# Will this change to a Trainium2 kernel pass its check?

The kernel runs 4 model parts in a row (aimv2, gmlpb, mamba370, rnnt) on the 8 cores of one Trainium2 chip. It is written with Tile and Bass and kept as a source tree under src/, which a build step joins into one file. The check builds it, runs it in the instruction-level simulator with the race detector on, and compares the outputs with a reference. The source before the change passes.

## The change

~~~diff
--- a/src/aimv2/mlp.py
+++ b/src/aimv2/mlp.py
@@ -1,11 +1,14 @@
 from concourse import bass
 from src.aimv2.config import DK, HT, LOADS
 from src.common.env import ACT, ALU
-from src.common.tables import EXP_TANH, LOG_EXP, use
+from src.common.tables import EXP_TANH, LOG_EXP, WITH_TANH, use
 N = 96
 COLS = 128 * HT
+C_UNITS = (0, 2, 0, 1, 1, 3, 0, 1, 1, 2, 0)
 def silu_times(env, out, tmp, gate, up):
     nc = env.nc
+    if env.act_table not in WITH_TANH:
+        use(env, EXP_TANH)
     nc.scalar.activation(out=tmp, in_=gate, func=ACT.Tanh, scale=0.5)
     nc.vector.scalar_tensor_tensor(out=tmp, in0=tmp, scalar=1.0, in1=gate, op0=ALU.add, op1=ALU.mult)
     nc.vector.scalar_tensor_tensor(out=out, in0=tmp, scalar=0.5, in1=up, op0=ALU.mult, op1=ALU.mult)
@@ -33,12 +36,13 @@
             for j in range(2):
                 for k in range(DK):
                     nc.tensor.matmul(ps[:, j], w[:, j, k, 128 * i : 128 * i + 128], h2[:, :, k, :], start=k == 0, stop=k == DK - 1)
-            env.background("c", 0 if m == 0 else 2 if m + 1 == HT else 1)
+            env.background("c", C_UNITS[m])
             silu_times(env, self.hid[:, m], env.tile("act_ab")[:], ps[:, 0], ps[:, 1])
         use(env, LOG_EXP)
         steps = self.project(0, (2, 3))
-        for _ in range(3):
+        for _ in range(5):
             next(steps)
+        env.background("c", 3)
         env.background("rest", 2)
         next(steps)
         return self.y0T
@@ -48,9 +52,8 @@
         for m in range(HT):
             for d in range(4):
                 nc.tensor.matmul(accs[d // 2][:, d % 2], self.down[half][:, m, 128 * d : 128 * d + 128], self.hid[:, m], start=m == 0 and d % 2 == 0, stop=m == HT - 1 and d % 2 == 1)
-            if m == HT // 2:
+            if m % 3 == 2 or m == HT - 1:
                 yield
-        yield
         mine, theirs, got = env.tile(f"part_own{half}"), env.tile(f"part_peer{half}"), env.exchange.tiles[f"part_got{half}"]
         for j, acc in enumerate(accs):
             cut = slice(2 * j, 2 * j + 2)
--- a/src/aimv2/mlp_tp.py
+++ b/src/aimv2/mlp_tp.py
@@ -9,13 +9,14 @@
 class MlpTp:
     def __init__(self, env):
         self.env = env
-    def load(self):
-        env, ins = self.env, self.env.ins
-        self.w, self.w_dn = env.tile("w_guC"), env.tile("w_dnC")
-        cols = bass.ds(env.pid * TP, TP)
+    def load_up(self):
+        env, ins, cols = self.env, self.env.ins, bass.ds(self.env.pid * TP, TP)
+        self.w = env.tile("w_guC")
         env.stream.weights(self.w, *((self.w[:, j], ins[f"aimv2_w_{key}"][:, cols].rearrange("(k p) h -> p k h", p=128)) for j, key in enumerate(("gate", "up"))))
+    def load_down(self):
+        env, self.w_dn = self.env, self.env.tile("w_dnC")
         for m, (h0, n) in enumerate(TP_TILES):
-            env.stream.load(self.w_dn[:n, m, :], ins["aimv2_w_down"][bass.ds(env.pid * TP + h0, n), :])
+            env.stream.load(self.w_dn[:n, m, :], env.ins["aimv2_w_down"][bass.ds(env.pid * TP + h0, n), :])
     def run(self, x2, h2):
         env, nc = self.env, self.env.nc
         (back,), all_h2 = env.boxes, env.exchange.tiles["h2_c_all"]
@@ -23,7 +24,7 @@
         yield
         hid = env.tile("hid_c")
         for m, (h0, n) in enumerate(TP_TILES):
-            ps = [env.bank(b, [128, CORES, C]) for b in (4, 5)]
+            ps = [env.bank(b, [128, CORES, C]) for b in ((4, 5) if m else (6, 7))]
             for j in range(2):
                 for k in range(DK):
                     nc.tensor.matmul(ps[j][:n], self.w[:, j, k, h0 : h0 + n], all_h2[:, :, k, :], start=k == 0, stop=k == DK - 1)
--- a/src/aimv2/oproj.py
+++ b/src/aimv2/oproj.py
@@ -1,6 +1,6 @@
 from src.aimv2.config import D, DK, HEADS, PARTS
 from src.common.env import ACT, ALU
-from src.common.norms import rsqrt
+from src.common.norms import rsqrt, rsqrt_slow
 HALF = DK // 2
 def products(env, part, w_o, got, banks):
     n = PARTS[part][0]
@@ -15,17 +15,20 @@
     nc, n = env.nc, PARTS[part][0]
     x2, xg, sq, rs = (env.tile(f"{k}_{part}") for k in ("x2", "xg", "sq", "rs"))
     h2 = env.exchange.tiles["h2_ab"] if part == "ab" else env.tile("h2_c")
-    total, cuts = env.bank(bank, [128, n]), [slice(HALF * j, HALF * j + HALF) for j in range(2)]
+    cuts = [slice(HALF * j, HALF * j + HALF) for j in range(2)]
     for cut, ps in zip(cuts, products):
         nc.vector.tensor_tensor(out=x2[:, cut], in0=ps[:], in1=xT[:, cut], op=ALU.add)
         nc.scalar.activation(out=sq[:, cut], in_=x2[:, cut], func=ACT.Square)
         for d in range(cut.start, cut.stop):
             nc.vector.tensor_scalar(out=xg[:, d, :], in0=x2[:, d, :], scalar1=vec.col("g_m", d), scalar2=None, op0=ALU.mult)
+    yield
+    total = env.bank(bank, [128, n])
     for d in range(DK):
         nc.tensor.matmul(total[:], env.consts.ones[:], sq[:, d, :], start=d == 0, stop=d == DK - 1)
-    rsqrt(env, rs[:], total[:], 1.0 / D)
+    (rsqrt if part == "ab" else rsqrt_slow)(env, rs[:], total[:], 1.0 / D)
+    yield
     own = h2[:, 0] if part == "ab" else h2[:]
     for cut in cuts:
         last = nc.vector.tensor_tensor(out=own[:, cut], in0=xg[:, cut], in1=rs[:].unsqueeze(1).to_broadcast([128, HALF, n]), op=ALU.mult)
-    return x2, h2, last
+    yield x2, h2, last
 
--- a/src/aimv2/plan.py
+++ b/src/aimv2/plan.py
@@ -23,11 +23,11 @@
         "w_dn1": Buf([128, HT, 512], BF16, "a_mlp", "a_down"),
         "hid_ab": Buf([128, HT, 2, 96], BF16, "a_mlp", "a_down"),
         "act_ab": Buf([128, 2, 96], F32, "a_mlp", "a_mlp2", 3),
-        "w_guC": Buf([128, 2, DK, 352], BF16, "g_in", "r_mlp"),
+        "w_guC": Buf([128, 2, DK, 352], BF16, "a_down", "r_mlp"),
         "w_dnC": Buf([128, 3, 1024], BF16, "g_in", "end"),
         "h2_c_all": Buf([128, 8, DK, 64], BF16, "start", "r_mlp"),
-        "act_c": Buf([128, 512], F32, "g_spat", "end", 2),
-        "hid_c": Buf([128, 3, 512], BF16, "g_spat", "end"),
+        "act_c": Buf([128, 512], F32, "g_in", "end", 2),
+        "hid_c": Buf([128, 3, 512], BF16, "g_in", "end"),
         "part_c": Buf([128, 8, DK, 64], BF16, "m_mix", "end"),
         "sums_c": Buf([128, 8, DK, 64], BF16, "m_out", "end"),
     }
--- a/src/aimv2/stages.py
+++ b/src/aimv2/stages.py
@@ -43,7 +43,7 @@
         self.vec.turn(4)
     def cross(self):
         env = self.env
-        self.x2, self.h2, sent = normed(env, "ab", products(env, "ab", self.w_o, self.got, (0, 1)), self.xT["ab"], self.vec, 2)
+        *_, (self.x2, self.h2, sent) = normed(env, "ab", products(env, "ab", self.w_o, self.got, (0, 1)), self.xT["ab"], self.vec, 2)
         env.exchange.swap(self.h2[:, 1], self.h2[:, 0])
         env.stream.hold(sent)
         self.mlp.load_down(1)
@@ -68,9 +68,10 @@
         for half in products(env, "c", self.w_o, got, (6, 7)):
             ps.append(half)
             yield
-        x2, h2, _ = normed(env, "c", ps, self.xT["c"], self.vec, 4)
-        yield
-        yield from self.tp.run(x2, h2)
+        for step in normed(env, "c", ps, self.xT["c"], self.vec, 6):
+            if step is None:
+                yield
+        yield from self.tp.run(*step[:2])
         for half in range(2):
             send(env, "c", rows(env, "c", self.tp.y0T, half, 5), half)
             yield
--- a/src/common/consts.py
+++ b/src/common/consts.py
@@ -8,7 +8,7 @@
     "pick": Buf([128, 4, 128], BF16, "start", LAST),
     "mean": Buf([128, 128], BF16, "start", LAST),
     "tri": Buf([128, 512], BF16, "start", LAST),
-    "causal": Buf([128, 128], F32, "start", LAST),
+    "after": Buf([128, 128], BF16, "start", LAST),
     "half": Buf([128, 2], F32, "start", LAST),
     "eps": Buf([128, 1], F32, "start", LAST),
 }
@@ -20,7 +20,7 @@
         nc.vector.memset(self.eps[:], 1e-05)
         self.half = env.tile("half")
         nc.vector.memset(self.half[:], -0.5)
-        self.ident, self.ones, self.tri, self.causal = (env.tile(n) for n in ("ident", "ones", "tri", "causal"))
+        self.ident, self.ones, self.tri, self.after = (env.tile(n) for n in ("ident", "ones", "tri", "after"))
         nc.gpsimd.memset(one[:], 1.0)
         nc.gpsimd.affine_select(out=self.ident[:], in_=one[:, :128], pattern=[[-1, 128]], compare_op=ALU.is_equal, fill=0.0, base=0, channel_multiplier=1)
         nc.gpsimd.affine_select(out=self.tri[:], in_=one[:], pattern=[[1, 512]], compare_op=ALU.is_ge, fill=0.0, base=0, channel_multiplier=-1)
@@ -29,6 +29,5 @@
         nc.gpsimd.tensor_scalar(out=self.mean[:], in0=one[:, :128], scalar1=1.0 / 512, scalar2=None, op0=ALU.mult)
         self.pick = env.tile("pick")
         nc.gpsimd.affine_select(out=self.pick[:], in_=one[:].rearrange("p (j m) -> p j m", j=4), pattern=[[-32, 4], [0, 128]], compare_op=ALU.is_equal, fill=0.0, base=0, channel_multiplier=1)
-        nc.gpsimd.memset(self.causal[:], 0.0)
-        nc.gpsimd.affine_select(out=self.causal[:], in_=self.causal[:], pattern=[[1, 128]], compare_op=ALU.is_ge, fill=-1e30, base=0, channel_multiplier=-1)
+        nc.gpsimd.affine_select(out=self.after[:], in_=one[:, :128], pattern=[[-1, 128]], compare_op=ALU.is_gt, fill=0.0, base=0, channel_multiplier=1)
 
--- a/src/common/norms.py
+++ b/src/common/norms.py
@@ -8,6 +8,9 @@
     n = in_.shape[0]
     env.nc.vector.tensor_scalar(out=out, in0=in_, scalar1=scale, scalar2=1e-05, op0=ALU.mult, op1=ALU.add)
     env.nc.gpsimd.tensor_tensor(out=out, in0=out, in1=env.consts.half[:n, : out.shape[1]], op=ALU.pow)
+def rsqrt_slow(env, out, in_, scale):
+    env.nc.vector.tensor_scalar(out=out, in0=in_, scalar1=scale, scalar2=1e-05, op0=ALU.mult, op1=ALU.add)
+    env.nc.gpsimd.tensor_tensor(out=out, in0=out, in1=env.consts.half[:, :1].to_broadcast(list(out.shape)), op=ALU.pow)
 def rms_scale(env, ps, sq, rs, x, nk, size):
     nc = env.nc
     nc.scalar.activation(out=sq, in_=x, func=ACT.Square)
--- a/src/common/tables.py
+++ b/src/common/tables.py
@@ -1,5 +1,6 @@
 LOG_EXP, EXP_TANH = "natural_log_exp_and_others", "exp_and_others"
 GELU, SILU, SIGMOID = "gelu_apprx_tanh_and_others", "silu_and_others", "sigmoid_and_others"
+WITH_TANH = (EXP_TANH, GELU, SILU, SIGMOID)
 def use(env, name):
     if getattr(env, "act_table", None) != name:
         env.act_table = name
--- a/src/gmlpb/spatial.py
+++ b/src/gmlpb/spatial.py
@@ -9,6 +9,6 @@
         add_row(env, ps[:].rearrange("p c n -> p (c n)"), prm.short, cut, 0, start=True, stop=False)
         for r in range(CORES):
             nc.tensor.matmul(ps[:], side[:, r, P * h : P * h + P], prm.w_posT[:, r, cut], start=False, stop=r == CORES - 1)
-        nc.scalar.copy(out=mixed[:, :, h, at : at + n], in_=ps[:])
-    return mixed
+        sent = nc.scalar.copy(out=mixed[:, :, h, at : at + n], in_=ps[:])
+    return mixed, sent
 
--- a/src/gmlpb/stages.py
+++ b/src/gmlpb/stages.py
@@ -14,7 +14,8 @@
         env, nc, vec = self.env, self.env.nc, self.prm.vec
         h, tmp = env.tile("g_h"), [env.tile(f"g_ln_{n}") for n in ("c", "sq", "rs")]
         for step, _ in enumerate(layer_norm(env, env.banks([0, 1]), h[:], env.y0T[:, :DK, :], tmp, DK, D)):
-            env.background("c", step)
+            env.background("rest", 1)
+            env.background("c", 1 - step)
         for k in range(DK):
             g, b = vec.col("g_a", k), vec.col("b_a", k)
             if k % 2:
@@ -22,6 +23,7 @@
             else:
                 nc.vector.tensor_scalar(out=h[:, k, :], in0=h[:, k, :], scalar1=g, scalar2=b, op0=ALU.mult, op1=ALU.add)
         use(env, GELU)
+        env.background("c", 2)
         self.h = h
     def project(self, first_rows):
         env = self.env
@@ -33,14 +35,15 @@
         env.background("rest", 1)
         gate_half(env, self.prm, self.h, self.u, 0, CT // 2, (2, 3))
         first_rows()
-        env.background("c", 2)
+        env.background("c", 3)
     def spatial(self):
         env = self.env
-        mixed = spatial(env, self.prm, self.side)
+        mixed, sent = spatial(env, self.prm, self.side)
         env.exchange.broadcast(self.got[:].rearrange("p (r h) n -> p r h n", r=CORES), mixed[:], rearrange="R p S h n -> S p R h n")
-        env.background("c", 1)
+        env.stream.hold(sent)
         gate_half(env, self.prm, self.h, self.u, CT // 2, CT, (0, 1, 2))
         env.background("rest", 1)
+        env.background("c", 3)
     def finish(self):
         self.env.y1 = out_proj(self.env, self.prm, self.u, self.got)
     def emit(self):
--- a/src/mamba370/decay.py
+++ b/src/mamba370/decay.py
@@ -12,9 +12,18 @@
             for a in range(b + 1):
                 nc.tensor.matmul(ps[:, b, :], tri[:, 128 * (b - a) : 128 * (b - a) + 128], self.da[:, a, :], start=a == 0, stop=a == b)
         nc.vector.tensor_scalar(out=self.minus_run[:], in0=ps[:], scalar1=-1.0, scalar2=None, op0=ALU.mult)
-    def along(self, h, bank):
-        nc, ps = self.env.nc, self.env.bank(bank, [128, T])
+    def later(self):
+        env, shape = self.env, [128, TILES, 128]
+        self.after = env.tile("m_after")
+        for h in range(MYH):
+            env.nc.vector.tensor_tensor(out=self.after[:, h], in0=env.consts.after[:].unsqueeze(1).to_broadcast(shape), in1=self.da[:, :, h : h + 1].to_broadcast(shape), op=ALU.mult)
+    def exponents(self, h, banks):
+        nc, tri, rest = self.env.nc, self.env.consts.tri, T - 128
+        near, far = (self.env.bank(b, [128, n]) for b, n in zip(banks, (T, rest)))
         for a in range(TILES):
-            nc.tensor.matmul(ps[:, 128 * a :], self.da[:, a, h : h + 1].to_broadcast([128, 128]), self.env.consts.tri[:, : T - 128 * a], start=a == 0, stop=a == TILES - 1)
-        return ps
+            nc.tensor.matmul(near[:, 128 * a : 128 * a + 128], self.after[:, h, a, :], tri[:, :128], start=True, stop=True)
+        for a in range(TILES):
+            at, n = (0, rest) if a == 0 else (128 * (a - 1), T - 128 * a)
+            nc.tensor.matmul(far[:, at:], self.da[:, a, h : h + 1].to_broadcast([128, 128]), tri[:, T - n :] if a == 0 else tri[:, :n], start=a == 0, stop=a == TILES - 1)
+        return near, far
 
--- a/src/mamba370/mix.py
+++ b/src/mamba370/mix.py
@@ -8,35 +8,31 @@
         self.env, self.prm, self.proj, self.decay = env, prm, proj, decay
         self.ut = proj.u[:, :, 3:]
         self.send, self.cb, self.vdt = (env.tile(f"m_{n}") for n in ("send", "cb", "vdt"))
-        self.run, self.arg, self.link = {}, {}, {}
+        self.exps, self.link = {}, {}
     def pairs(self):
-        nc, ut, cb = self.env.nc, self.ut, self.cb
+        nc, ut, cb, tri = self.env.nc, self.ut, self.cb, self.env.consts.tri
         for b in range(TILES):
             ps, n = self.env.bank(6 + b % 2, [128, T]), T - 128 * b
             nc.tensor.matmul(ps[:, :n], ut[:, 2, 128 * b : 128 * b + 128], ut[:, 3, 128 * b :], start=True, stop=True)
-            nc.vector.tensor_copy(out=cb[:, 128 * b : 128 * b + 128], in_=ps[:, :128])
+            nc.vector.tensor_tensor(out=cb[:, 128 * b : 128 * b + 128], in0=ps[:, :128], in1=tri[:, :128], op=ALU.mult)
             if b in REST:
                 at, w = REST[b]
                 nc.vector.tensor_copy(out=cb[:, at : at + w], in_=ps[:, 128:n])
     def values(self):
         nc = self.env.nc
         for b in range(TILES):
-            ps = self.env.bank(6 + b % 2, [128, 2, 128], BF16)
+            ps = self.env.bank(b % 2, [128, 2, 128], BF16)
             for c in range(2):
                 nc.tensor.transpose(out=ps[:, c, :], in_=self.ut[:, c, 128 * b : 128 * b + 128], identity=self.env.consts.ident[:])
             dt = self.proj.dt[:, b, :].unsqueeze(2).to_broadcast([128, MYH, E])
             nc.vector.tensor_tensor(out=self.vdt[:, b].rearrange("p (h e) -> p h e", e=E), in0=ps[:].rearrange("p c (h e) -> p (c h) e", e=E), in1=dt, op=ALU.mult)
-    def masked(self, h, bank):
-        env, nc = self.env, self.env.nc
-        self.run[h], self.arg[h] = self.decay.along(h, bank), env.tile("m_arg")
-        for b in range(TILES):
-            cut = slice(128 * b, 128 * b + 128)
-            nc.vector.scalar_tensor_tensor(out=self.arg[h][:, cut], in0=self.run[h][:, cut], scalar=self.decay.minus_run[:, b, h : h + 1], in1=env.consts.causal[:], op0=ALU.add, op1=ALU.add)
+    def exponents(self, h):
+        self.exps[h] = self.decay.exponents(h, (2, 3) if h % 2 == 0 else (6, 7))
     def fade(self, h):
-        nc, fade = self.env.nc, self.env.tile("m_fade")
-        nc.scalar.activation(out=fade[:, :T], in_=self.arg[h][:], func=ACT.Exp)
+        nc, fade, (near, far) = self.env.nc, self.env.tile("m_fade"), self.exps[h]
+        nc.scalar.activation(out=fade[:, :T], in_=near[:], func=ACT.Exp)
         for b, (at, n) in REST.items():
-            nc.scalar.activation(out=fade[:, at : at + n], in_=self.run[h][:, T - n :], func=ACT.Exp, bias=self.decay.minus_run[:, b, h : h + 1])
+            nc.scalar.activation(out=fade[:, at : at + n], in_=far[:, T - 128 - n :], func=ACT.Exp, bias=self.decay.minus_run[:, b, h : h + 1])
         self.link[h] = fade
     def product(self, h, rows):
         nc, fade = self.env.nc, self.link[h]
@@ -51,16 +47,17 @@
         env, nc = self.env, self.env.nc
         accs = [env.bank(c, [128, T]) for c in range(2)]
         use(env, EXP_TANH)
-        self.fade(0)
+        for h in range(2):
+            self.fade(h)
         for c in range(2):
             nc.tensor.matmul(accs[c][:], self.prm.skip[:, c, :], self.ut[:, c, :], start=True, stop=False)
         for h in range(MYH):
-            if h + 1 < MYH:
-                self.fade(h + 1)
             if h + 2 < MYH:
-                self.masked(h + 2, 2 + h % 2)
-            env.background("c", 2 if h else 3)
+                self.exponents(h + 2)
             self.product(h, accs[h // 2][E * (h % 2) : E * (h % 2) + E])
+            if h + 2 < MYH:
+                self.fade(h + 2)
+                env.background("w_o", 1)
             if h % 2:
                 c = h // 2
                 for out, view in zip(seq_views(self.send[:, :, c]), ("seq", "rest")):
--- a/src/mamba370/norm_in.py
+++ b/src/mamba370/norm_in.py
@@ -12,6 +12,5 @@
     ps, hT, dims = env.bank(1, [128, DK, A], BF16), env.tile("m_h"), h[:].rearrange("t (p k) -> t k p", k=DK)
     for k in range(DK):
         nc.tensor.transpose(out=ps[:, k, :], in_=dims[:, k, :], identity=env.consts.ident[:A, :A])
-    nc.vector.tensor_copy(out=hT[:], in_=ps[:])
-    return hT
+    return hT, nc.vector.tensor_copy(out=hT[:], in_=ps[:])
 
--- a/src/mamba370/out.py
+++ b/src/mamba370/out.py
@@ -15,7 +15,7 @@
         for d in range(DK):
             at = 128 * (DK * j + d)
             for k in range(KT):
-                nc.tensor.matmul(ps[:, d, :], self.prm.w_o[:, k, at : at + 128], self.flat[:, k, :], start=k == 0, stop=k == KT - 1)
+                nc.tensor.matmul(ps[:, d, :], self.prm.w_o[k][:, at : at + 128], self.flat[:, k, :], start=k == 0, stop=k == KT - 1)
                 if k % 8 == 7:
                     yield
         ins = nc.vector.tensor_tensor(out=y[:], in0=ps[:], in1=self.rs[:].unsqueeze(1).to_broadcast([128, DK, A]), op=ALU.mult)
--- a/src/mamba370/params.py
+++ b/src/mamba370/params.py
@@ -6,7 +6,7 @@
 from src.mamba370.config import COLS, DK, E, INNER, MYH, TAPS, VAL, WIDTH
 class Params:
     def __init__(self, env):
-        self.env, self.ins = env, env.ins
+        self.env, self.ins, self.w_o = env, env.ins, []
     def load_small(self):
         env, load, ins, pid = self.env, self.env.stream.aside, self.ins, self.env.nc.gpsimd.partition_id()
         taps = ins["mamba370_taps"]
@@ -28,11 +28,11 @@
         srcs = [("val", w_u[:, bass.ds(env.pid * VAL, VAL)]), ("pg", w_u[:, INNER : INNER + 256]), ("gate", ins["mamba370_w_z"][:, :])]
         moves = [(COLS[key], half, src[512 * half : 512 * half + 512, :].rearrange("(p k) c -> p k c", k=DK)) for key, src in srcs for half in range(2)]
         env.stream.weights(self.raw, *((self.raw[:, half, :, c : c + n], src) for (c, n), half, src in moves))
-    def load_out(self, first, last):
-        if first == 0:
-            self.w_o = self.env.tile("m_w_o")
-        w_o = self.ins["mamba370_w_o"].rearrange("(k p) d -> p k d", p=128)
-        self.env.stream.weights(self.w_o, (self.w_o[:, first:last, :], w_o[:, first:last, :]))
+    def load_out(self, half):
+        w, src = self.env.tile(f"m_w_o{half}"), self.ins["mamba370_w_o"].rearrange("(k p) d -> p k d", p=128)
+        n = w.shape[1]
+        self.env.stream.weights(w, (w[:], src[:, n * half : n * half + n, :]))
+        self.w_o += [w[:, k, :] for k in range(n)]
     def prepare(self):
         env, nc, vec = self.env, self.env.nc, self.vec
         self.w, self.diag, self.skip, self.heads = (env.tile(f"m_{n}") for n in ("w", "diag", "skip", "heads"))
@@ -64,9 +64,9 @@
         for h in range(MYH):
             lo = E * (h % 2)
             nc.vector.tensor_scalar(out=self.skip[lo : lo + E, h // 2, :], in0=env.consts.ident[lo : lo + E, :], scalar1=heads[lo : lo + E, 2, h : h + 1], scalar2=None, op0=ALU.mult)
-    def prepare_out(self, first, last):
-        for k in range(first, last):
-            self.env.nc.vector.tensor_scalar(out=self.w_o[:, k, :], in0=self.w_o[:, k, :], scalar1=self.vec.col("g_o", k), scalar2=None, op0=ALU.mult)
+    def prepare_out(self, half):
+        for k in range(8 * half, 8 * half + 8):
+            self.env.nc.vector.tensor_scalar(out=self.w_o[k], in0=self.w_o[k], scalar1=self.vec.col("g_o", k), scalar2=None, op0=ALU.mult)
             if k % 2:
                 yield
 
--- a/src/mamba370/plan.py
+++ b/src/mamba370/plan.py
@@ -15,7 +15,8 @@
         "m_heads": Buf([128, 3, MYH], F32, "g_in", "m_mix"),
         "tiny_row": Buf([128, 3 * MYH], BF16, "start", "m_in"),
         "m_skip": Buf([128, 2, 128], BF16, "g_in", "m_mix"),
-        "m_w_o": Buf([128, INNER // 128, OUT], BF16, "m_in", "r_rec"),
+        "m_w_o0": Buf([128, INNER // 256, OUT], BF16, "g_spat", "r_rec"),
+        "m_w_o1": Buf([128, INNER // 256, OUT], BF16, "m_in", "r_rec"),
         "m_junk": Buf([64, 512], BF16, "m_in", "m_in"),
         "m_rs": Buf([64, 1], F32, "m_in", "m_in"),
         "m_h_rows": Buf([64, 512], BF16, "m_in", "m_in"),
@@ -29,7 +30,7 @@
         "m_run_r": Buf([128, TILES, MYH], F32, "m_in", "m_mix"),
         "m_cb": Buf([128, PACK], BF16, "m_in", "m_mix"),
         "m_vdt": Buf([128, TILES, VAL], BF16, "m_in", "m_mix"),
-        "m_arg": Buf([128, T], F32, "m_mix", "m_mix", 3),
+        "m_after": Buf([128, MYH, TILES, 128], BF16, "m_in", "m_mix"),
         "m_fade": Buf([128, PACK], BF16, "m_mix", "m_mix", 3),
         "m_send": Buf([128, 8, 2, 64], BF16, "m_mix", "m_out"),
         "m_got": Buf([128, 8, 2, 64], BF16, "start", "r_rec"),
--- a/src/mamba370/project.py
+++ b/src/mamba370/project.py
@@ -17,7 +17,7 @@
     def softplus(self, out, in_):
         env, nc, shape = self.env, self.env.nc, [128, TILES, MYH]
         x, e = env.tile("m_sp0"), env.tile("m_sp1")
-        env.stream.hold(nc.vector.tensor_tensor(out=x[:], in0=in_, in1=self.prm.heads[:, 0:1, :].to_broadcast(shape), op=ALU.add))
+        nc.vector.tensor_tensor(out=x[:], in0=in_, in1=self.prm.heads[:, 0:1, :].to_broadcast(shape), op=ALU.add)
         nc.vector.scalar_tensor_tensor(out=e[:], in0=x[:], scalar=-1.0, in1=x[:], op0=ALU.mult, op1=ALU.min)
         use(env, LOG_EXP)
         nc.scalar.activation(out=e[:], in_=e[:], func=ACT.Exp)
--- a/src/mamba370/stages.py
+++ b/src/mamba370/stages.py
@@ -11,7 +11,10 @@
         self.env, self.prm = env, Params(env)
     def enter(self):
         env, self.h_all = self.env, self.env.exchange.tiles["m_h_all"]
-        env.exchange.broadcast(self.h_all[:], norm_in(env)[:], repeat="R p k n -> S p R k n")
+        h, sent = norm_in(env)
+        env.exchange.broadcast(self.h_all[:], h[:], repeat="R p k n -> S p R k n")
+        env.stream.hold(sent)
+        self.prm.load_out(1)
         self.rows = spread(env, env.y1)
     def scan(self):
         env, prm = self.env, self.prm
@@ -25,13 +28,16 @@
         d.by_row()
         for c in (2, 3, 0, 1):
             conv(env, prm, p.u, c)
+        d.later()
+        env.background("w_o", 3)
         m = Mix(env, prm, p, d)
+        p.banks = env.banks([0, 1])
         for c in (4, 5):
             p.channels(c)
         m.pairs()
-        for h in range(2):
-            m.masked(h, 2 + h)
+        m.exponents(0)
         m.values()
+        m.exponents(1)
         m.heads()
         self.got = env.exchange.tiles["m_got"]
         env.exchange.broadcast(self.got[:], m.send[:], rearrange="R p S c n -> S p R c n")
--- a/src/rnnt/recur.py
+++ b/src/rnnt/recur.py
@@ -29,8 +29,8 @@
         nc.vector.tensor_tensor(out=trail[:, :, i, :], in0=d[:], in1=n[:], op=ALU.add)
         nc.vector.tensor_tensor(out=state[:], in0=d[:], in1=n[:], op=ALU.add)
         old = state[:]
-        bg("y2", 1)
-        bg("c", (0, 0, 1, 1, 1, 1, 1, 1, 2, 3)[i])
+        bg("c", (1, 1, 1, 1, 1, 1, 1, 0, 2, 3)[i])
+        bg("y2", (0, 0, 0, 0, 0, 1, 1, 3, 3, 2)[i])
     use(env, LOG_EXP)
     return trail
 
--- a/src/schedule.py
+++ b/src/schedule.py
@@ -44,29 +44,29 @@
             gmlpb.prm.load_in()
             bg.add("rest", aimv2.rest())
             aimv2.feed_forward()
+            aimv2.tp.load_up()
             mamba.prm.load()
-            gmlpb.prm.load_out()
             gmlpb.norm()
             gmlpb.project(aimv2.first_rows)
-            aimv2.tp.load()
+            gmlpb.prm.load_out()
+            aimv2.tp.load_down()
             bg.add("m", mamba.prm.prepare())
             bg("m", 5)
-            warm(env, 5, 2)
             gmlpb.spatial()
-            warm(env, 6, 3)
+            mamba.prm.load_out(0)
             gmlpb.finish()
+            bg("c", 2)
             mamba.enter()
             gmlpb.emit()
             bg.finish("rest")
             bg.finish("m")
-            bg("c", 6)
+            bg("c", 4)
+            for half in range(2):
+                bg.add("w_o", mamba.prm.prepare_out(half))
             mamba.scan()
-            mamba.prm.load_out(0, 16)
             rnnt.prm.fetch("w_in", "w_back")
-            for _ in mamba.prm.prepare_out(0, 16):
-                pass
-            bg("c", 9)
-            warm(env, 6, 3)
+            bg.finish("w_o")
+            bg("c", 5)
             mamba.finish()
             rnnt.prm.fetch("w_o")
             stores = chain(*(box.thirds() for box in (env.y0_boxes["ab", 0], env.y0_boxes["ab", 1], env.outbox[1])))
~~~

## Review

The diff changes calls in src/schedule.py: background units, loads of weights and warm. This look, taken from that hunk, reads the whole schedule before the change. Which stages call bg, finish, load and warm, and in which order do they stand?

~~~text
$ cat -n src/schedule.py | sed -n '1,80p'
1	from itertools import chain, zip_longest
2	from concourse import mybir
3	from src.aimv2 import mlp_tp
4	from src.aimv2 import plan as aimv2_plan
5	from src.aimv2.emit import boxes, store_c
6	from src.aimv2.stages import Aimv2
7	from src.common import consts, vectors
8	from src.common.background import Background, warm
9	from src.common.env import Env
10	from src.common.exchange import Exchange
11	from src.common.pipeline import Pipeline
12	from src.common.sends import Outbox
13	from src.common.stream import Stream
14	from src.gmlpb import plan as gmlpb_plan
15	from src.gmlpb.stages import Gmlpb
16	from src.mamba370 import plan as mamba_plan
17	from src.mamba370.stages import Mamba
18	from src.rnnt import plan as rnnt_plan
19	from src.rnnt.stages import Rnnt
20	E = mybir.EngineType
21	STAGES = "start a_norm a_qkv a_att a_oproj a_mlp a_mlp2 a_down g_in g_spat g_out m_in m_mix m_out r_in r_rec r_mlp end".split()
22	REMOTE = "got_ab got_c h2_ab part_got0 part_got1 g_side_all g_got h2_c_all m_h_all m_x_rows m_got".split()
23	def run(tc, ins, outs):
24	    bufs = consts.BUFS | aimv2_plan.bufs() | gmlpb_plan.bufs() | mamba_plan.bufs() | rnnt_plan.bufs()
25	    with Env(tc, ins, outs, STAGES, bufs) as env:
26	        env.stream, env.background, env.pipeline = Stream(env), Background(), Pipeline(env)
27	        env.y0_boxes, env.outbox = boxes(env), {i: Outbox(env, f"y{i}", outs[i][:, :]) for i in (1, 2, 3)}
28	        bg = env.background
29	        env.boxes = mlp_tp.boxes(env)
30	        env.exchange = Exchange(env, REMOTE, [o.box for o in (*env.y0_boxes.values(), *env.outbox.values())] + env.boxes, 20)
31	        with env.exchange.open(), tc.manual_schedule(engines={E.PE, E.Activation, E.DVE, E.SP, E.Pool}):
32	            vectors.clear_rows(env, ("aimv2", "gmlpb", "mamba", "rnnt", "long_row", "short_row", "tiny_row"))
33	            env.consts = consts.Consts(env)
34	            aimv2, gmlpb, mamba, rnnt = Aimv2(env), Gmlpb(env), Mamba(env), Rnnt(env)
35	            aimv2.attend(gmlpb.prm.load_early, lambda: [layer.prm.load_small() for layer in (gmlpb, mamba, rnnt)])
36	            gmlpb.prm.gains((5, 6, 7))
37	            aimv2.cross()
38	            stores = list(gmlpb.prm.turn_pos(range(4), (4, 5, 6, 7)))
39	            for keep in stores + list(gmlpb.prm.turn_pos((4, 5), (4, 5))):
40	                keep()
41	            gmlpb.prm.vec.turn(6)
42	            warm(env, 4, 4)
43	            gmlpb.prm.sort_pos()
44	            gmlpb.prm.load_in()
45	            bg.add("rest", aimv2.rest())
46	            aimv2.feed_forward()
47	            mamba.prm.load()
48	            gmlpb.prm.load_out()
49	            gmlpb.norm()
50	            gmlpb.project(aimv2.first_rows)
51	            aimv2.tp.load()
52	            bg.add("m", mamba.prm.prepare())
53	            bg("m", 5)
54	            warm(env, 5, 2)
55	            gmlpb.spatial()
56	            warm(env, 6, 3)
57	            gmlpb.finish()
58	            mamba.enter()
59	            gmlpb.emit()
60	            bg.finish("rest")
61	            bg.finish("m")
62	            bg("c", 6)
63	            mamba.scan()
64	            mamba.prm.load_out(0, 16)
65	            rnnt.prm.fetch("w_in", "w_back")
66	            for _ in mamba.prm.prepare_out(0, 16):
67	                pass
68	            bg("c", 9)
69	            warm(env, 6, 3)
70	            mamba.finish()
71	            rnnt.prm.fetch("w_o")
72	            stores = chain(*(box.thirds() for box in (env.y0_boxes["ab", 0], env.y0_boxes["ab", 1], env.outbox[1])))
73	            for _ in zip_longest(rnnt.prm.fetch_slowly("w_mup", "w_mdown"), stores):
74	                pass
75	            bg.add("y2", mamba.rest())
76	            rnnt.recur()
77	            env.outbox[2].store([lambda t: t[:, :]])
78	            store_c(env)
79	            rnnt.finish()
~~~

The schedule shows bg.add and bg.finish around the stages, store_c at line 78 and the imports of Background and Outbox. This look follows the import at line 8. How does Background step a generator, and what happens when a name is absent or exhausted?

~~~text
$ cat -n src/common/background.py | sed -n '1,40p'
1	class Background:
2	    def __init__(self):
3	        self.chains = {}
4	    def add(self, name, gen):
5	        self.chains.setdefault(name, []).append(gen)
6	    def __call__(self, name, n=1):
7	        chain = self.chains.get(name, [])
8	        while n and chain:
9	            try:
10	                next(chain[0])
11	                n -= 1
12	            except StopIteration:
13	                chain.pop(0)
14	    def finish(self, name):
15	        self(name, 10**6)
16	def warm(env, n, bank=7):
17	    ps = env.bank(bank, [128, 512])
18	    for i in range(n):
19	        env.nc.tensor.matmul(ps[:], env.consts.ident[:], env.consts.tri[:], start=i == 0, stop=i == n - 1)
~~~

The schedule imports boxes and store_c at line 5 and calls store_c at line 78, after rnnt.recur, whose units of background c the diff changes. Which sends and boxes does the c generator feed, and what does store_c assume about them?

~~~text
$ cat -n src/aimv2/emit.py | sed -n '1,60p'
1	from src.aimv2.config import PARTS
2	from src.common.arena import BF16
3	from src.common.sends import Outbox
4	from src.common.tokens import A, B, B0, C, C0, CORES
5	def rows(env, part, y0T, half, bank):
6	    nc, n = env.nc, PARTS[part][0]
7	    ps, y = env.bank(bank, [n, 4, 128], BF16), env.tile(f"y0_{part}{half}")
8	    for k in range(4):
9	        nc.tensor.transpose(out=ps[:, k, :], in_=y0T[:, 4 * half + k, :], identity=env.consts.ident[:])
10	    nc.vector.tensor_copy(out=y[:], in_=ps[:].rearrange("p k d -> p (k d)"))
11	    return y
12	def boxes(env):
13	    rows = {"ab": slice(0, C0), "c": slice(C0, C0 + CORES * C)}
14	    return {(p, h): Outbox(env, f"y0_{p}{h}", env.outs[0][r, 512 * h : 512 * h + 512]) for p, r in rows.items() for h in range(2)}
15	def send(env, part, y, half):
16	    places = {"ab": ((0, A, 0), (A, B, B0)), "c": ((0, C, 0),)}[part]
17	    env.y0_boxes[part, half].send([(y[at : at + n, :], lambda out, r, n=n, base=base: out[base + n * r : base + n * r + n, :]) for at, n, base in places])
18	def store_c(env):
19	    for half in range(2):
20	        env.y0_boxes["c", half].store([lambda t: t[:, :]])
~~~

The diff turns normed into a generator and shifts yields in src/aimv2/stages.py. This look reads the file the hunk names. How many yields stand in the c generator, and what does each unit issue?

~~~text
$ cat -n src/aimv2/stages.py | sed -n '20,95p'
20	        for key, tiles in (("k", (2, 3)), ("q", (4, 5)), ("v", (6, 7, 8, 9))):
21	            qkv.load(key)
22	            norm.load(tiles)
23	        env.load_pid()
24	        own = {"ab": own_x(env, "ab")}
25	        self.vec.load(env.stream.load)
26	        for i in range(2):
27	            self.mlp.load_up(i)
28	        self.w_o, self.got, self.mix = env.tile("w_o"), env.exchange.tiles["got_ab"], {p: env.tile(f"mix_{p}") for p in PARTS}
29	        env.stream.weights(self.w_o, (self.w_o[:], env.ins["aimv2_w_o"].rearrange("(k p) d -> p k d", p=128)))
30	        own["c"] = own_x(env, "c")
31	        load_pos()
32	        self.mlp.load_up(2, (0,))
33	        self.xT = {}
34	        norm.run(lambda: self.xT.update(ab=own_xT(env, "ab", own["ab"], 0)))
35	        load_small()
36	        for n, sent in pipelined(env, qkv, [(self.mix["ab"], i) for i in range(6)] + [(self.mix["c"], i) for i in (6, 7)]):
37	            if n == 6:
38	                env.exchange.broadcast(self.got[:], self.mix["ab"][:], rearrange="R p S k -> S p R k")
39	                env.stream.hold(sent)
40	                self.mlp.load_up(2, (1,))
41	                self.mlp.load_down(0)
42	        self.xT["c"] = own_xT(env, "c", own["c"], 3)
43	        self.vec.turn(4)
44	    def cross(self):
45	        env = self.env
46	        self.x2, self.h2, sent = normed(env, "ab", products(env, "ab", self.w_o, self.got, (0, 1)), self.xT["ab"], self.vec, 2)
47	        env.exchange.swap(self.h2[:, 1], self.h2[:, 0])
48	        env.stream.hold(sent)
49	        self.mlp.load_down(1)
50	        env.background.add("c", in_background(env, self.qkv, self.mix["c"], (8, 9)))
51	        env.background.add("c", self.rest_of_c())
52	    def feed_forward(self):
53	        self.env.y0T = self.mlp.run(self.h2, self.x2)
54	        self.env.stream.hold(self.mlp.sent)
55	    def first_rows(self):
56	        self.env.y0_rows = rows(self.env, "ab", self.env.y0T, 0, 3)
57	    def rest(self):
58	        env = self.env
59	        yield from self.mlp.project(1, (4, 5))
60	        send(env, "ab", env.y0_rows, 0)
61	        send(env, "ab", rows(env, "ab", env.y0T, 1, 7), 1)
62	        yield
63	    def rest_of_c(self):
64	        env, got = self.env, self.env.exchange.tiles["got_c"]
65	        env.exchange.broadcast(got[:], self.mix["c"][:], rearrange="R p S k -> S p R k")
66	        yield
67	        ps = []
68	        for half in products(env, "c", self.w_o, got, (6, 7)):
69	            ps.append(half)
70	            yield
71	        x2, h2, _ = normed(env, "c", ps, self.xT["c"], self.vec, 4)
72	        yield
73	        yield from self.tp.run(x2, h2)
74	        for half in range(2):
75	            send(env, "c", rows(env, "c", self.tp.y0T, half, 5), half)
76	            yield
~~~

Background steps a chain while n is truthy and goes silent when it is empty; emit.py lines 18 to 20 show store_c storing both c boxes, whose sends end rest_of_c. From the bg calls in the diff: where does each unit of background stand in src/rnnt?

~~~text
$ grep -rnE 'background\(|bg\(|\.background|hold\(|def (tile|bank|banks|stage|enter|place)|causal|yield$|\.along|masked|stage\(' src/rnnt
src/rnnt/params.py:19:                yield
src/rnnt/recur.py:5:    nc, trail, bg = env.nc, env.tile("r_trail"), env.background
src/rnnt/recur.py:32:        bg("y2", 1)
src/rnnt/recur.py:33:        bg("c", (0, 0, 1, 1, 1, 1, 1, 1, 2, 3)[i])
src/rnnt/mlp.py:2:from src.common.background import warm
src/rnnt/mlp.py:8:    nc, col, banks, bg = env.nc, prm.vec.col, env.banks([0, 1, 2, 3]), env.background
~~~

The rest_of_c lines 63 to 76 show one broadcast unit, the product units, a normed unit and then tp.run. The diff hunk in src/aimv2/mlp_tp.py changes its loads and banks. How many units does tp.run have?

~~~text
$ cat -n src/aimv2/mlp_tp.py | sed -n '1,75p'
1	from concourse import bass
2	from src.aimv2.config import DK, TP, TP_TILES
3	from src.aimv2.mlp import silu_times
4	from src.common.arena import BF16
5	from src.common.env import ALU
6	from src.common.tokens import C, CORES
7	def boxes(env):
8	    return [env.nc.dram_tensor("part_c_box", [CORES, 128, DK, C], BF16)]
9	class MlpTp:
10	    def __init__(self, env):
11	        self.env = env
12	    def load(self):
13	        env, ins = self.env, self.env.ins
14	        self.w, self.w_dn = env.tile("w_guC"), env.tile("w_dnC")
15	        cols = bass.ds(env.pid * TP, TP)
16	        env.stream.weights(self.w, *((self.w[:, j], ins[f"aimv2_w_{key}"][:, cols].rearrange("(k p) h -> p k h", p=128)) for j, key in enumerate(("gate", "up"))))
17	        for m, (h0, n) in enumerate(TP_TILES):
18	            env.stream.load(self.w_dn[:n, m, :], ins["aimv2_w_down"][bass.ds(env.pid * TP + h0, n), :])
19	    def run(self, x2, h2):
20	        env, nc = self.env, self.env.nc
21	        (back,), all_h2 = env.boxes, env.exchange.tiles["h2_c_all"]
22	        env.exchange.broadcast(all_h2[:], h2[:], repeat="R p k n -> S p R k n")
23	        yield
24	        hid = env.tile("hid_c")
25	        for m, (h0, n) in enumerate(TP_TILES):
26	            ps = [env.bank(b, [128, CORES, C]) for b in (4, 5)]
27	            for j in range(2):
28	                for k in range(DK):
29	                    nc.tensor.matmul(ps[j][:n], self.w[:, j, k, h0 : h0 + n], all_h2[:, :, k, :], start=k == 0, stop=k == DK - 1)
30	                    if k % 4 == 3:
31	                        yield
32	            silu_times(env, hid[:n, m, :], env.tile("act_c")[:n], *(p[:n].rearrange("p r c -> p (r c)") for p in ps))
33	            yield
34	        banks, part = env.banks([4, 5]), env.tile("part_c")
35	        for d in range(DK):
36	            ps = banks.tile([128, CORES, C])
37	            for m, (_, n) in enumerate(TP_TILES):
38	                nc.tensor.matmul(ps[:], self.w_dn[:n, m, 128 * d : 128 * d + 128], hid[:n, m, :], start=m == 0, stop=m == 2)
39	            nc.scalar.copy(out=part[:, :, d, :], in_=ps[:])
40	            yield
41	        sums, self.y0T = env.tile("sums_c"), env.tile("y0T_c")
42	        env.exchange.broadcast(back[:], part[:], rearrange="R p S d n -> S R p d n")
43	        env.stream.load(sums[:].rearrange("p r d n -> p r (d n)"), back[:].rearrange("r p d n -> p r (d n)"))
44	        yield
45	        ps = env.bank(4, [128, DK, C])
46	        for r in range(CORES):
47	            nc.tensor.matmul(ps[:], env.consts.ident[:], sums[:, r], start=r == 0, stop=r == CORES - 1)
48	            yield
49	        nc.vector.tensor_tensor(out=self.y0T[:], in0=ps[:], in1=x2[:], op=ALU.add)
50	        yield
~~~

The c units end in send on an Outbox, imported in emit.py at line 3 from src/common/sends.py. Which semaphore does a send increment, and which count does store await?

~~~text
$ cat -n src/common/sends.py | sed -n '1,60p'
1	from concourse import mybir
2	from concourse.replica_groups import get_cc_xor_peer_info
3	from src.common.arena import BF16
4	from src.common.exchange import ARMS, POOL
5	from src.common.tokens import CORES
6	SP = mybir.EngineType.SP
7	INCS = sum(get_cc_xor_peer_info(r, r).peer_dma_mask.bit_count() for r in range(1, CORES))
8	class Outbox:
9	    def __init__(self, env, name, out):
10	        self.env, self.out = env, out
11	        self.box = env.nc.dram_tensor(f"outbox_{name}", list(out.shape), BF16)
12	    def send(self, parts, own=True):
13	        env, box, x = self.env, self.box, self.env.exchange
14	        sem = x.sem()
15	        for arm in env.tc.SwitchCoreId([POOL], n=ARMS):
16	            rank = arm.logical % CORES
17	            for rows, view in parts:
18	                if rank:
19	                    x.point(arm.logical, rank, view(box, rank), rows, sem)
20	                elif own:
21	                    env.nc.gpsimd.dma_start(out=view(box, 0), in_=rows)
22	            if rank == 0:
23	                x.cc.wait_inc(sem, INCS * len(parts), acquire=[box[:, :]])
24	    def thirds(self):
25	        n = self.out.shape[0] // 3
26	        for i in range(3):
27	            self.store([lambda t: t[n * i : n * i + n, :]])
28	            yield
29	    def store(self, views, rows=()):
30	        for arm in self.env.tc.SwitchCoreId([SP], n=ARMS):
31	            if arm.logical % CORES == 0:
32	                for src, view in rows:
33	                    self.env.nc.sync.dma_start(out=view(self.out, 0), in_=src)
34	                for view in views:
35	                    self.env.nc.sync.dma_start(out=view(self.out), in_=view(self.box))
~~~

The run in mlp_tp.py yields 34 times if DK is 8, and store in sends.py lines 29 to 35 has no count of its own, so store_c depends on finished c sends. From the call at stages.py line 50: how many units does in_background give, where else is c stepped, and how does layer_norm yield?

~~~text
$ grep -rnE 'def (in_background|pipelined|layer_norm|tile|bank|banks|hold)|in_background|background\("|bg\("|^ +yield|consts\.causal|^(DK|HT|TILES|PARTS|PACK|REST|T|MYH|OUT|CT) *=|^(DK|HT)' src
src/main.py:5:def tile_stack_aimv2_gmlpb_mamba370_rnnt_kernel(tc, ins: dict, outs: list) -> None:
src/aimv2/stages.py:1:from src.aimv2.attention import in_background, pipelined
src/aimv2/stages.py:50:        env.background.add("c", in_background(env, self.qkv, self.mix["c"], (8, 9)))
src/aimv2/stages.py:59:        yield from self.mlp.project(1, (4, 5))
src/aimv2/stages.py:62:        yield
src/aimv2/stages.py:66:        yield
src/aimv2/stages.py:70:            yield
src/aimv2/stages.py:72:        yield
src/aimv2/stages.py:73:        yield from self.tp.run(x2, h2)
src/aimv2/stages.py:76:            yield
src/aimv2/config.py:7:TILES = T // 128
src/aimv2/config.py:8:PARTS = {"ab": (A + B, range(0, 6)), "c": (C, range(6, 10))}
src/aimv2/mlp.py:36:            env.background("c", 0 if m == 0 else 2 if m + 1 == HT else 1)
src/aimv2/mlp.py:42:        env.background("rest", 2)
src/aimv2/mlp.py:52:                yield
src/aimv2/mlp.py:53:        yield
src/aimv2/mlp.py:62:        yield
src/aimv2/mlp.py:64:        yield
src/aimv2/mlp_tp.py:23:        yield
src/aimv2/mlp_tp.py:31:                        yield
src/aimv2/mlp_tp.py:33:            yield
src/aimv2/mlp_tp.py:40:            yield
src/aimv2/mlp_tp.py:44:        yield
src/aimv2/mlp_tp.py:48:            yield
src/aimv2/mlp_tp.py:50:        yield
src/aimv2/attention.py:46:def pipelined(env, qkv, jobs):
src/aimv2/attention.py:69:        yield n, n and blocks[n - 1].sent
src/aimv2/attention.py:72:    yield n + 1, b.sent
src/aimv2/attention.py:73:def in_background(env, qkv, mix, tiles):
src/aimv2/attention.py:78:        yield
src/aimv2/attention.py:80:        yield
src/aimv2/attention.py:82:        yield
src/aimv2/attention.py:86:        yield
src/aimv2/attention.py:89:        yield
src/aimv2/oproj.py:13:        yield ps
src/schedule.py:53:            bg("m", 5)
src/schedule.py:62:            bg("c", 6)
src/schedule.py:68:            bg("c", 9)
src/common/sends.py:28:            yield
src/common/arena.py:40:    def tile(self, name, shape=None):
(73 lines in all)
~~~

The grep pointed to in_background at attention.py lines 73 to 89, with yields inside possible loops; its output stopped at 40 of 73 lines, so gmlpb and mamba stay open. Are these units multiplied by tiles, and which banks do they hold?

~~~text
$ cat -n src/aimv2/attention.py | sed -n '28,92p'
28	            for j in range(HALF):
29	                nc.tensor.transpose(out=ps[:, j, :], in_=self.p[:, 128 * (HALF * h + j) : 128 * (HALF * h + j + 1)], identity=self.env.consts.ident[:])
30	            nc.vector.tensor_copy(out=self.pt[:, HALF * h : HALF * h + HALF, :], in_=ps[:, :HALF, :])
31	    def values(self):
32	        nc = self.env.nc
33	        self.acc = self.ps[1][:, HALF : HALF + 2, :].rearrange("p a b -> p (a b)").bitcast(F32)
34	        for j in range(TILES):
35	            nc.tensor.matmul(self.acc, self.pt[:, j, :], self.qkv.v[:, j, :], start=j == 0, stop=j == TILES - 1)
36	    def inverse(self):
37	        self.env.nc.vector.reciprocal(out=self.inv, in_=self.total)
38	    def divide(self):
39	        self.o = self.env.tile("att_o")
40	        self.env.nc.scalar.activation(out=self.o[:], in_=self.acc, func=ACT.Copy, scale=self.inv)
41	    def turn_back(self, bank):
42	        self.back = bank[:, HALF + 2, :]
43	        self.env.nc.tensor.transpose(out=self.back, in_=self.o[:], identity=self.env.consts.ident[:])
44	    def emit(self):
45	        self.sent = self.env.nc.scalar.copy(out=self.out, in_=self.back.rearrange("p (c n) -> p c n", c=self.out.shape[1]))
46	def pipelined(env, qkv, jobs):
47	    blocks = [Block(env, qkv, mix, i, 3 * (n % 2), (6, 7)) for n, (mix, i) in enumerate(jobs)]
48	    for b in blocks[:2]:
49	        b.scores()
50	        b.top_of_row()
51	    blocks[0].exp()
52	    qkv.values_left()
53	    blocks[1].exp()
54	    qkv.queries_left()
55	    for n, b in enumerate(blocks):
56	        if n and n + 1 < len(blocks):
57	            blocks[n + 1].exp()
58	        b.turn()
59	        b.inverse()
60	        if n:
61	            blocks[n - 1].turn_back(b.ps[0])
62	        if n + 2 < len(blocks):
63	            blocks[n + 2].scores()
64	            blocks[n + 2].top_of_row()
65	        b.values()
66	        if n:
67	            blocks[n - 1].emit()
68	        b.divide()
69	        yield n, n and blocks[n - 1].sent
70	    b.turn_back(b.ps[1])
71	    b.emit()
72	    yield n + 1, b.sent
73	def in_background(env, qkv, mix, tiles):
74	    for i in tiles:
75	        b = Block(env, qkv, mix, i, 4, (7, 3))
76	        b.scores()
77	        b.top_of_row()
78	        yield
79	        b.exp()
80	        yield
81	        b.turn()
82	        yield
83	        b.values()
84	        b.inverse()
85	        b.divide()
86	        yield
87	        b.turn_back(b.ps[1])
88	        b.emit()
89	        yield
~~~

The schedule starts rest with mlp.project on banks 4 and 5, which tp.run also takes for tiles after the first. The diff moves the yields in src/aimv2/mlp.py. After which unit of rest are banks 4 and 5 read out for the last time?

~~~text
$ cat -n src/aimv2/mlp.py | sed -n '10,72p'
10	    nc.vector.scalar_tensor_tensor(out=tmp, in0=tmp, scalar=1.0, in1=gate, op0=ALU.add, op1=ALU.mult)
11	    nc.vector.scalar_tensor_tensor(out=out, in0=tmp, scalar=0.5, in1=up, op0=ALU.mult, op1=ALU.mult)
12	class Mlp:
13	    def __init__(self, env):
14	        self.env, self.w, self.up, self.down = env, [], {}, {}
15	    def load_up(self, i, parts=(0, 1)):
16	        env, at, (m0, n) = self.env, (self.env.pid % 2) * COLS, LOADS[i]
17	        if i not in self.up:
18	            self.up[i] = env.tile(f"w_gu{i}")
19	            self.w += [(self.up[i], m) for m in range(n)]
20	        w, src = self.up[i], [env.ins[f"aimv2_w_{key}"] for key in ("gate", "up")]
21	        env.stream.weights(w, *((w[:, j], src[j][:, bass.ds(at + 128 * m0, 128 * n)].rearrange("(k p) h -> p k h", p=128)) for j in parts))
22	    def load_down(self, half):
23	        w, at = self.env.tile(f"w_dn{half}"), (self.env.pid % 2) * COLS
24	        src = self.env.ins["aimv2_w_down"][bass.ds(at, COLS), 512 * half : 512 * half + 512]
25	        self.env.stream.weights(w, (w[:], src.rearrange("(h p) d -> p h d", p=128)))
26	        self.down[half] = w
27	    def run(self, h2, x2):
28	        env, nc, banks = self.env, self.env.nc, self.env.banks([0, 1, 2])
29	        self.hid, self.y0T, self.x2 = env.tile("hid_ab"), env.tile("y0T_ab"), x2
30	        use(env, EXP_TANH)
31	        for m, (w, i) in enumerate(self.w):
32	            ps = banks.tile([128, 2, 2, N])
33	            for j in range(2):
34	                for k in range(DK):
35	                    nc.tensor.matmul(ps[:, j], w[:, j, k, 128 * i : 128 * i + 128], h2[:, :, k, :], start=k == 0, stop=k == DK - 1)
36	            env.background("c", 0 if m == 0 else 2 if m + 1 == HT else 1)
37	            silu_times(env, self.hid[:, m], env.tile("act_ab")[:], ps[:, 0], ps[:, 1])
38	        use(env, LOG_EXP)
39	        steps = self.project(0, (2, 3))
40	        for _ in range(3):
41	            next(steps)
42	        env.background("rest", 2)
43	        next(steps)
44	        return self.y0T
45	    def project(self, half, banks):
46	        env, nc = self.env, self.env.nc
47	        accs = [env.bank(b, [128, 2, 2, N]) for b in banks]
48	        for m in range(HT):
49	            for d in range(4):
50	                nc.tensor.matmul(accs[d // 2][:, d % 2], self.down[half][:, m, 128 * d : 128 * d + 128], self.hid[:, m], start=m == 0 and d % 2 == 0, stop=m == HT - 1 and d % 2 == 1)
51	            if m == HT // 2:
52	                yield
53	        yield
54	        mine, theirs, got = env.tile(f"part_own{half}"), env.tile(f"part_peer{half}"), env.exchange.tiles[f"part_got{half}"]
55	        for j, acc in enumerate(accs):
56	            cut = slice(2 * j, 2 * j + 2)
57	            self.sent = (nc.scalar.copy if j else nc.vector.tensor_copy)(out=theirs[:, cut], in_=acc[:, :, 1])
58	        env.exchange.swap(got[:], theirs[:])
59	        for j, acc in enumerate(accs):
60	            cut, at = slice(2 * j, 2 * j + 2), 4 * half + 2 * j
61	            nc.vector.tensor_tensor(out=mine[:, cut], in0=acc[:, :, 0], in1=self.x2[:, at : at + 2], op=ALU.add)
62	        yield
63	        nc.vector.tensor_tensor(out=self.y0T[:, 4 * half : 4 * half + 4], in0=mine[:], in1=got[:], op=ALU.add)
64	        yield
~~~

in_background yields five times for each of tiles 8 and 9, so 10 units, and c ends with the two sends. Mlp.project reads its banks for the last time in the unit that ends at line 62. From the truncated list: which further calls step c or rest, and what do DK and TP_TILES stand at?

~~~text
$ grep -rnE '(bg|background)(\.finish)?\(|^(D|DK|HT|D, .*|.*TP_TILES|TP|MYH|STEPS|HIDDEN) *=|.*MYH.* = |for .* in (range\(10\)|.*steps)|chains|enumerate\(layer_norm|uninit|nan' src
src/aimv2/stages.py:50:        env.background.add("c", in_background(env, self.qkv, self.mix["c"], (8, 9)))
src/aimv2/config.py:9:TP_TILES = [(0, 128), (128, 128), (256, 96)]
src/aimv2/mlp.py:36:            env.background("c", 0 if m == 0 else 2 if m + 1 == HT else 1)
src/aimv2/mlp.py:42:        env.background("rest", 2)
src/aimv2/attention.py:73:def in_background(env, qkv, mix, tiles):
src/schedule.py:53:            bg("m", 5)
src/schedule.py:60:            bg.finish("rest")
src/schedule.py:61:            bg.finish("m")
src/schedule.py:62:            bg("c", 6)
src/schedule.py:68:            bg("c", 9)
src/common/background.py:3:        self.chains = {}
src/common/background.py:5:        self.chains.setdefault(name, []).append(gen)
src/common/background.py:7:        chain = self.chains.get(name, [])
src/gmlpb/stages.py:16:        for step, _ in enumerate(layer_norm(env, env.banks([0, 1]), h[:], env.y0T[:, :DK, :], tmp, DK, D)):
src/gmlpb/stages.py:17:            env.background("c", step)
src/gmlpb/stages.py:33:        env.background("rest", 1)
src/gmlpb/stages.py:36:        env.background("c", 2)
src/gmlpb/stages.py:41:        env.background("c", 1)
src/gmlpb/stages.py:43:        env.background("rest", 1)
src/mamba370/mix.py:62:            env.background("c", 2 if h else 3)
src/mamba370/config.py:2:HEADS, MYH, E, N = 32, 4, 64, 128
src/rnnt/recur.py:32:        bg("y2", 1)
src/rnnt/recur.py:33:        bg("c", (0, 0, 1, 1, 1, 1, 1, 1, 2, 3)[i])
src/rnnt/config.py:3:D, DK = 512, 4
src/rnnt/mlp.py:31:    bg.finish("c")
~~~

No further call steps c before store_c in the schedule's printed order; finish("c") stands at rnnt/mlp.py line 31. By the diff c gets 46 units against 51 if DK is 8, so store_c is emitted before the sends into its boxes. Whether the library refuses, fills with NaN or reports a race decides the outcome: what do its lines say?

~~~text
$ grep -rnE '[Uu]ninit|not written|unwritten|before (it is |being )?written|never written|fill.*nan|nan.*fill|require_finite|require_nnan|class .*Race|[Rr]ace (detect|cond)|detect_race' lib/concourse
(library or docs, not printed)
~~~

The search in lib/concourse pointed to race detection on by default in bass.py line 1412 and to the fields require_finite and require_nnan in default_simulator.py lines 239 and 240; it did not show how an unwritten DRAM box is treated. Open too are the yields of layer_norm, aimv2's DK, and memory placement. Does the check report the early store of the c boxes, and as what?

## Verdict

1. The change redistributes the units of background c and adds one: normed now yields twice before its result. 2. Need: in_background 5 x 2 = 10 (attention.py 74-89); rest_of_c 1 + 2 + 2; tp.run 1 + 15 + 8 + 1 + 8 + 1 = 34, with DK likely 8; sends 2. Sum 51, before the change 50. 3. Supply before store_c, with layer_norm likely yielding twice: old 11 + 1 + 2 + 1 + 6 + 9 + 9 + 11 = 50, exactly enough. New: mlp 11 + 3, norm 1 + 2, project 3, spatial 3, schedule 2 + 4 + 5, recur 12, sum 46. 4. Both c sends therefore remain when schedule.py line 78 emits store_c; finish("c") in rnnt/mlp.py line 31 likely emits them afterwards. 5. Before, the wait_inc with acquire of the box (sends.py 23) preceded the store on core 0. Now the SP store reads the c boxes first, and the other cores' writes into core 0's box likely have nothing that orders them after that read. 6. Banks: Mlp.project's last bank reads end at mlp.py line 61; tp.run's first tile moves to 6 and 7, later ones use 4 and 5; order against c not fully worked, open. 7. Open: placement of w_guC, hid_c, m_w_o0 and m_after; Mix banks; stream.hold; gpsimd pow. 8. The store ahead of its sends weighs most: a data race, with NaN from unwritten DRAM as the less likely report.

Forecast: data race.

## The check

~~~text
tile_stack_aimv2_gmlpb_mamba370_rnnt.py: 51 modules, 1787 lines
E   concourse.bass_interp.WorkerRaceCondition: Worker process crashed during simulation: 1 (exit code 1)
E   Worker 1 raised bass_rust.RaceCondition: Multi-core race on outbox_y0_c0: prior op issued by core 3, current op issued by core 0 (detected on core 0)
E   READ(outbox_y0_c0) without proper synchronization with prior op WRITE(outbox_y0_c0) that updates collective_16_88 to 16, but this READ only waited on collective_16_88 >= 0. The current op is SDMA packets on HWDGE queue of SP (qSPDynamicHW) engines 0,1,2,3,4,5,6,7,8,9,10,11,12,13,14,15 (#156 on engine 0).
E   Prior Instruction I-5508 :  PL RemoteDMAHostgenTriggerAnt wait:S[monotonic_255]>=R[Pool_monotonic_255_cnt] out=[dt.bfloat16@outbox_y0_c0_set+98304:[[1, 1], [1, 32768]]] in=[dt.bfloat16@y0_c0_0_5493_set:[[512, 64], [1, 512]]] local_sem_update=SyncUpdate(sync_type='semaphore', id=149, ant_name='DMAHOSTGEN1_88', update_mode='sem-add-imm', update_value=16, update_reg=None) dma_engine_masks=[65535] alu_ops=[0] n_srcs=[1] n_dsts=[1] dst_core_ids=[4] dst_routing_ids=[0] dst_write_sems=[124] dst_write_sem_names=['collective_16_88'] src_core_ids=[256] src_read_sems=[256] src_read_sem_names=['']  layer=timed_kernel
E   Current Instruction I-5393 :  SP DMACopy wait:S[DMAHW6_88]>=64 out=[dt.bfloat16@out_0_set+786432:[[1024, 512], [1, 512]]] in=[dt.bfloat16@outbox_y0_c0_set:[[512, 512], [1, 512]]] queue=qSPDynamicHW mode=Copy oob_is_err=True cce_op=AluOpType.bypass single_packet=False ant_dge_precooked=False  update:S[DMAHW6_88]+=16 layer=timed_kernel
E   Prior WRITE AP: PhysicalAccessPattern(ap=[[1, 1], [1, 32768]], offset=98304, dtype=dt.bfloat16, dynamic_ap_info=None, memref='outbox_y0_c0', memsetref='outbox_y0_c0_set', shape_register=None, bass_ap=None)
E   Current READ AP: PhysicalAccessPattern(ap=[[512, 512], [1, 512]], offset=0, dtype=dt.bfloat16, dynamic_ap_info=None, memref='outbox_y0_c0', memsetref='outbox_y0_c0_set', shape_register=None, bass_ap=None)
E   Shadow view of prior WRITE:2522
E   Shadow view of current READ:2543
E   Prior Instruction Traceback:
E     File "test_sim_stack_aimv2_gmlpb_mamba370_rnnt.py", line 1161, in test_tile_stack_aimv2_gmlpb_mamba370_rnnt
E       _rtest()
E     File "test_sim_stack_aimv2_gmlpb_mamba370_rnnt.py", line 867, in test_tile_stack_aimv2_gmlpb_mamba370_rnnt
E       _ret = tile_stack_aimv2_gmlpb_mamba370_rnnt_kernel(tc, ins, outs)
E     File "src/main.py:6, in tile_stack_aimv2_gmlpb_mamba370_rnnt_kernel
E       schedule__run(tc, ins, outs)
E     File "src/schedule.py:79, in schedule__run
E       rnnt.finish()
E     File "src/rnnt/stages.py:12, in finish
E       rnnt_mlp__emit(self.env, rnnt_mlp__mlp(self.env, self.prm, self.trail))
E     File "src/rnnt/mlp.py:31, in rnnt_mlp__mlp
E       bg.finish("c")
E     File "src/common/background.py:15, in finish
E       self(name, 10**6)
E     File "src/common/background.py:10, in __call__
E       next(chain[0])
E     File "src/aimv2/stages.py:76, in rest_of_c
E       aimv2_emit__send(env, "c", aimv2_emit__rows(env, "c", self.tp.y0T, half, 5), half)
E     File "src/aimv2/emit.py:17, in aimv2_emit__send
E       env.y0_boxes[part, half].send([(y[at : at + n, :], lambda out, r, n=n, base=base: out[base + n * r : base + n * r + n, :]) for at, n, base in places])
E     File "src/common/sends.py:19, in send
E       x.point(arm.logical, rank, view(box, rank), rows, sem)
E     File "src/common/exchange.py:31, in point
E       self.cc.remote_dma(dst, src, remote_sem=sem, pid=peer.peer_pid, routing_id=peer.peer_routing_id, dma_engine_mask=peer.peer_dma_mask)
E     File "concourse/tile.py", line 1128, in remote_dma
E   Current Instruction Traceback:
E     File "test_sim_stack_aimv2_gmlpb_mamba370_rnnt.py", line 1161, in test_tile_stack_aimv2_gmlpb_mamba370_rnnt
E       _rtest()
E     File "test_sim_stack_aimv2_gmlpb_mamba370_rnnt.py", line 867, in test_tile_stack_aimv2_gmlpb_mamba370_rnnt
...
E       env.y0_boxes["c", half].store([lambda t: t[:, :]])
E     File "src/common/sends.py:35, in store
E       self.env.nc.sync.dma_start(out=view(self.out), in_=view(self.box))
E   caused by RuntimeError: in instruction I-5393: OpDebugInfo(OpDebugInfoData { op_name: None, tensorizer_id: None, filename: Some("tile_stack_aimv2_gmlpb_mamba370_rnnt.py"), lineno: Some(166), bass_funcname: Some("common_sends__Outbox.store"), kernel_name: Some("test_tile_stack_aimv2_gmlpb_mamba370_rnnt:timed_kernel"), 
1 failed
~~~

## Finding the cause

The output showed a race on outbox_y0_c0: the read by store_c and the write by a send emitted from finish("c") at rnnt/mlp.py line 31. What does rnnt.mlp do before and after line 31, and which banks does it hold there?

~~~text
$ cat -n src/rnnt/mlp.py | sed -n '1,60p'
1	from src.common.arena import BF16
2	from src.common.background import warm
3	from src.common.env import ACT, ALU
4	from src.common.norms import layer_norm
5	from src.common.tokens import seq_parts
6	from src.rnnt.config import D, DK, HT, T
7	def mlp(env, prm, trail):
8	    nc, col, banks, bg = env.nc, prm.vec.col, env.banks([0, 1, 2, 3]), env.background
9	    x, xb, h, hid, y3T = (env.tile(n) for n in ("r_x", "r_xb", "r_h", "r_hid", "y3T"))
10	    flat = trail[:].rearrange("p k i j -> p k (i j)")
11	    ps = banks.tile([128, DK, T])
12	    for d in range(DK):
13	        for k in range(DK):
14	            nc.tensor.matmul(ps[:, d, :], prm.w_o[:, k, 128 * d : 128 * d + 128], flat[:, k, :], start=k == 0, stop=k == DK - 1)
15	    for out in (xb, x):
16	        for d in range(DK):
17	            nc.vector.scalar_tensor_tensor(out=out[:, d, :], in0=ps[:, d, :], scalar=col("b_o", d), in1=env.y2T[:, d, :T], op0=ALU.add, op1=ALU.add)
18	        if out is xb:
19	            norm = layer_norm(env, banks, h[:], xb[:], [env.tile(f"r_ln_{n}") for n in ("c", "sq", "rs")], DK, D)
20	            next(norm)
21	            warm(env, 4, 6)
22	            next(norm)
23	            warm(env, 5, 6)
24	    for _ in norm:
25	        pass
26	    for d in range(DK):
27	        if d % 2:
28	            nc.scalar.activation(out=h[:, d, :], in_=h[:, d, :], func=ACT.Identity, scale=col("g_m", d), bias=col("b_m", d))
29	        else:
30	            nc.vector.tensor_scalar(out=h[:, d, :], in0=h[:, d, :], scalar1=col("g_m", d), scalar2=col("b_m", d), op0=ALU.mult, op1=ALU.add)
31	    bg.finish("c")
32	    up(env, prm, h, hid, [banks.tile([128, T]) for _ in range(4)])
33	    for d in range(DK):
34	        ps = banks.tile([128, T])
35	        for k in range(HT):
36	            nc.tensor.matmul(ps[:], prm.w_mdown[:, k, 128 * d : 128 * d + 128], hid[:, k, :], start=k == 0, stop=k == HT - 1)
37	        nc.vector.scalar_tensor_tensor(out=y3T[:, d, :], in0=ps[:], scalar=col("b_mdown", d), in1=x[:, d, :], op0=ALU.add, op1=ALU.add)
38	    return y3T
39	def up(env, prm, h, hid, tiles):
40	    nc, col = env.nc, prm.vec.col
41	    def product(m):
42	        def run(ps):
43	            for k in range(DK):
44	                ins = nc.tensor.matmul(ps[:], prm.w_mup[:, k, 128 * m : 128 * m + 128], h[:, k, :], start=k == 0, stop=k == DK - 1)
45	            return ins
46	        return run
47	    def copy(m):
48	        if m % 2:
49	            return lambda eng, ps: eng.activation(out=hid[:, m, :], in_=ps[:], func=ACT.Relu, bias=col("b_mup", m))
50	        return lambda eng, ps: eng.tensor_scalar(out=hid[:, m, :], in0=ps[:], scalar1=col("b_mup", m), scalar2=0.0, op0=ALU.add, op1=ALU.max)
51	    env.pipeline.run("mup", tiles, [(("dve", "act")[m % 2], product(m), copy(m)) for m in range(HT)], [h, hid, prm.w_mup, prm.vec.cols])
52	def emit(env, y3T):
53	    nc, ps, y = env.nc, env.bank(0, [T, DK, 128], BF16), env.tile("y3")
54	    for d in range(DK):
55	        nc.tensor.transpose(out=ps[:, d, :], in_=y3T[:, d, :], identity=env.consts.ident[:])
56	    nc.vector.tensor_copy(out=y[:], in_=ps[:].rearrange("p k d -> p (k d)"))
57	    parts = seq_parts(y)
58	    env.outbox[3].send(parts, own=False)
59	    env.outbox[3].store([lambda t: t[:, :].rearrange("(i s) d -> i s d", s=48)[:, 6:, :]], parts)
~~~

The traceback puts the c send after rnnt.recur, inside rnnt.finish. The diff gives the c units of each step in src/rnnt/recur.py. How many steps does the loop have, and which banks does it hold while c runs?

~~~text
$ cat -n src/rnnt/recur.py | sed -n '1,36p'
1	from src.common.env import ACT, ALU
2	from src.common.tables import LOG_EXP, SIGMOID, use
3	from src.rnnt.config import DK, SEQS, STEPS
4	def recur(env, prm, drive):
5	    nc, trail, bg = env.nc, env.tile("r_trail"), env.background
6	    use(env, SIGMOID)
7	    old = prm.h0T[:]
8	    for i in range(STEPS):
9	        prev = prm.h0T[:] if i == 0 else trail[:, :, i - 1, :]
10	        at = slice(SEQS * i, SEQS * i + SEQS)
11	        back = {}
12	        for gate, g0, bank in (("r", 0, 1), ("n", 8, 0), ("z", 4, 3)):
13	            ps = env.bank(bank, [128, DK, SEQS])
14	            back[gate] = ps[:]
15	            if gate != "n":
16	                for j in range(2):
17	                    nc.tensor.matmul(ps[:], env.consts.ident[:], drive[gate][:, j, i], start=j == 0, stop=False)
18	            for g in range(DK):
19	                for k in range(DK):
20	                    nc.tensor.matmul(ps[:, g, :], prm.w_back[:, k, 128 * (g0 + g) : 128 * (g0 + g) + 128], prev[:, k, :], start=gate == "n" and g == k == 0, stop=g == k == DK - 1)
21	        r, n, z, d, state = (env.tile(f"r_{k}") for k in ("r", "n", "z", "d", "state"))
22	        nc.scalar.activation(out=r[:], in_=back["r"], func=ACT.Sigmoid)
23	        nc.vector.tensor_tensor(out=n[:], in0=back["n"], in1=r[:], op=ALU.mult)
24	        nc.vector.tensor_tensor(out=n[:], in0=n[:], in1=drive["n"][:, :, at], op=ALU.add)
25	        nc.scalar.activation(out=n[:], in_=n[:], func=ACT.Tanh)
26	        nc.scalar.activation(out=z[:], in_=back["z"], func=ACT.Sigmoid)
27	        nc.vector.tensor_tensor(out=d[:], in0=old, in1=n[:], op=ALU.subtract)
28	        nc.vector.tensor_tensor(out=d[:], in0=d[:], in1=z[:], op=ALU.mult)
29	        nc.vector.tensor_tensor(out=trail[:, :, i, :], in0=d[:], in1=n[:], op=ALU.add)
30	        nc.vector.tensor_tensor(out=state[:], in0=d[:], in1=n[:], op=ALU.add)
31	        old = state[:]
32	        bg("c", (1, 1, 1, 1, 1, 1, 1, 0, 2, 3)[i])
33	        bg("y2", (0, 0, 0, 0, 0, 1, 1, 3, 3, 2)[i])
34	    use(env, LOG_EXP)
35	    return trail
~~~

Whether the order of store_c and rnnt.finish can change depends on what the changed schedule holds at its end. Do further statements stand after rnnt.finish, and which units of c does the changed text give?

~~~text
$ cat -n src/schedule.py | sed -n '40,90p'
40	                keep()
41	            gmlpb.prm.vec.turn(6)
42	            warm(env, 4, 4)
43	            gmlpb.prm.sort_pos()
44	            gmlpb.prm.load_in()
45	            bg.add("rest", aimv2.rest())
46	            aimv2.feed_forward()
47	            aimv2.tp.load_up()
48	            mamba.prm.load()
49	            gmlpb.norm()
50	            gmlpb.project(aimv2.first_rows)
51	            gmlpb.prm.load_out()
52	            aimv2.tp.load_down()
53	            bg.add("m", mamba.prm.prepare())
54	            bg("m", 5)
55	            gmlpb.spatial()
56	            mamba.prm.load_out(0)
57	            gmlpb.finish()
58	            bg("c", 2)
59	            mamba.enter()
60	            gmlpb.emit()
61	            bg.finish("rest")
62	            bg.finish("m")
63	            bg("c", 4)
64	            for half in range(2):
65	                bg.add("w_o", mamba.prm.prepare_out(half))
66	            mamba.scan()
67	            rnnt.prm.fetch("w_in", "w_back")
68	            bg.finish("w_o")
69	            bg("c", 5)
70	            mamba.finish()
71	            rnnt.prm.fetch("w_o")
72	            stores = chain(*(box.thirds() for box in (env.y0_boxes["ab", 0], env.y0_boxes["ab", 1], env.outbox[1])))
73	            for _ in zip_longest(rnnt.prm.fetch_slowly("w_mup", "w_mdown"), stores):
74	                pass
75	            bg.add("y2", mamba.rest())
76	            rnnt.recur()
77	            env.outbox[2].store([lambda t: t[:, :]])
78	            store_c(env)
79	            rnnt.finish()
~~~

The supply of c before store_c was counted as 46 with layer_norm taken to yield twice; the need of 51 takes aimv2's DK to be 8. At which lines of src/common/norms.py do yields stand?

~~~text
$ grep -rnE 'yield|def ' src/common/norms.py
3:def rsqrt(env, out, in_, scale):
7:def rsqrt_small(env, out, in_, scale):
11:def rsqrt_slow(env, out, in_, scale):
14:def rms_scale(env, ps, sq, rs, x, nk, size):
20:def layer_norm(env, banks, out, x, tmp, nk, size):
28:    yield
30:    yield
~~~

The reads showed two yields in layer_norm at norms.py lines 28 and 30, bg.finish("c") at rnnt/mlp.py line 31 and nothing after rnnt.finish at schedule.py line 79. Does the check pass when store_c is emitted after rnnt.finish, which issues the c sends still outstanding?

The race names outbox_y0_c0: core 0's SP read by Outbox.store against core 3's remote write from a send. The new counts of c give 46 units before store_c if STEPS is 10: 14 in feed_forward, 3 in norm, 3 in project, 3 in spatial, 2, 4 and 5 in schedule.py lines 58, 63 and 69, and 12 in recur. The chain likely needs 51 with aimv2's DK at 8. The sends are thus still in the chain when schedule.py line 78 emits the store; bg.finish("c") at rnnt/mlp.py line 31, under line 79, issues them after it. The wait_inc in sends.py line 23 then comes too late to guard the read. The change set this off by taking the units out of Mix.heads and reducing the nine units of c before mamba.finish to five.

~~~diff
--- a/src/schedule.py
+++ b/src/schedule.py
@@ -75,6 +75,6 @@
             bg.add("y2", mamba.rest())
             rnnt.recur()
             env.outbox[2].store([lambda t: t[:, :]])
+            rnnt.finish()
             store_c(env)
-            rnnt.finish()
 
~~~

The race on outbox_y0_c0 should disappear, because both c sends and their wait_inc are emitted before the stores that read the boxes. The check likely passes, since the order of the c units on the other engines is unchanged.

~~~text
tile_stack_aimv2_gmlpb_mamba370_rnnt.py: 51 modules, 1787 lines
Relative error of output 0 in the simulator: 3.546e-03
Relative error of output 1 in the simulator: 5.654e-03
Relative error of output 2 in the simulator: 7.380e-03
Relative error of output 3 in the simulator: 8.677e-03
1 passed
~~~

The fix was run again with one part left out at a time (lines of the changed kernel):
- src/schedule.py:78: needed; without it: E   concourse.bass_interp.WorkerFailure: Worker process crashed during simulation: 1 (exit code 1)
- src/schedule.py:79: needed; without it: E   concourse.bass_interp.WorkerRaceCondition: Worker process crashed during simulation: 1 (exit code 1)

## Why

The change gives chain "c" fewer units before store_c in src/schedule.py, 46 against 50 if STEPS is 10, while the added yield in normed raises its need from 50 to 51 if aimv2's DK is 8. Both sends of rest_of_c are then outstanding when Outbox.store emits its SP reads. bg.finish("c") at src/rnnt/mlp.py line 31, reached from rnnt.finish, emits them afterwards, with their cc.wait_inc. The run raised RaceCondition on outbox_y0_c0: core 3's write updates collective_16_88 to 16, while core 0's read waited on it only for >= 0. With store_c after rnnt.finish the check passed. The runs do not isolate which shifted unit was decisive.

The store that read outbox_y0_c0 before a send into it was emitted raced; with the c sends emitted ahead of their stores, the check passed.

Read before the verdict: src/schedule.py:1-80, src/common/background.py:1-40, src/aimv2/emit.py:1-60, src/aimv2/stages.py:20-95, src/aimv2/mlp_tp.py:1-75, src/common/sends.py:1-60, src/aimv2/attention.py:28-92, src/aimv2/mlp.py:10-72.
